# Will this change to a Trainium2 kernel pass its check?

The kernel runs 3 model parts in a row (electra, cnx2, lstm) on the 8 cores of one Trainium2 chip. It is written with Tile and Bass and kept as a source tree under src/, which a build step joins into one file. The check builds it, runs it in the instruction-level simulator with the race detector on, and compares the outputs with a reference. The source before the change passes.

## The change

~~~diff
--- a/src/common/stream.py
+++ b/src/common/stream.py
@@ -1,10 +1,9 @@
-from src.common.order import follow
 RING = 24
 class Stream:
     def __init__(self, kit):
         self.kit, self.turn = kit, 0
         self.ring = [kit.tc.alloc_semaphore(f"stream{i}") for i in range(RING)]
-    def load(self, queue, tile, parts, after=None):
+    def load(self, queue, tile, parts):
         if queue == "pool":
             for dst, src in parts:
                 self.kit.nc.gpsimd.dma_start(out=dst, in_=src)
@@ -12,14 +11,12 @@
         tc, engine = self.kit.tc, {"sp": self.kit.nc.sync, "act": self.kit.nc.scalar}[queue]
         sem = self.ring[self.turn % RING]
         self.turn += 1
-        with tc.tile_critical(name=f"load{self.turn}", done={(sem, 16 * len(parts)): [tile]}) as section:
+        with tc.tile_critical(name=f"load{self.turn}", done={(sem, 16 * len(parts)): [tile]}):
             for dst, src in parts:
                 engine.dma_start(out=dst, in_=src).then_inc(sem, 16)
-        if after is not None:
-            follow(self.kit, section, after.ins, "a load that should not run beside an exchange")
     def hold(self, sign):
         self.kit.nc.sync.dma_start(out=self.kit.held[:], in_=sign)
-    def run(self, loads, after=None):
+    def run(self, loads):
         for queue, tile, parts in loads:
-            self.load(queue, tile, parts, after)
+            self.load(queue, tile, parts)
 
--- a/src/electra/out.py
+++ b/src/electra/out.py
@@ -2,4 +2,6 @@
 def send(kit, ex):
     y0 = kit.y0
     ex.gather((kit.y0_d[FIRST:, :], y0[HALO : HALO + MAIN, :], "R p d -> S (R p) d"), (kit.y0_d[0:FIRST, :], y0[WINDOW:OWN, :], "R p d -> S (R p) d"))
+def store(kit):
+    kit.store(kit.outs[0], kit.y0_d)
 
--- a/src/lstm/leave.py
+++ b/src/lstm/leave.py
@@ -5,7 +5,9 @@
 def landing(kit, c):
     if c is CHUNKS[-1]:
         return kit.y1T_in[0 : c.rows].rearrange("p r a t -> p (r a t)")[:, 0:DIM]
-    return kit.part_in1[0 : c.rows, :] if c is CHUNKS[-2] else c.tile(kit, "y2_d")
+    if c is CHUNKS[-2]:
+        return kit.hT_in0[0 : c.rows].rearrange("p r k i -> p (r k i)")[:, 0:DIM]
+    return c.tile(kit, "y2_d")
 def total(kit, psum, ex, c):
     nc, parts, y2 = kit.nc, c.parts(kit), c.tile(kit, "y2_")
     ps = psum.tile([P, 512], F32, name="y2_ps", tag="one")
--- a/src/lstm/load.py
+++ b/src/lstm/load.py
@@ -30,11 +30,8 @@
 def feed_forward(kit):
     one = kit.ins["lstm_w_mup"].rearrange("(r c) n -> c r n", c=CELLS)
     two = one[P:CELLS, :, :].rearrange("p (j h) n -> h p j n", h=2)
-    up = [(kit.w_mup[:, 2 * i : 2 * i + 2, :], one[0:P, 2 * i : 2 * i + 2, :]) for i in range(4)]
-    up += [(kit.w_mup[i * GROUP : (i + 1) * GROUP, 8:K, :], two[i]) for i in range(2)]
-    src = kit.ins["lstm_w_mdown"].rearrange("(k p) n -> p k n", p=P)
-    down = [(kit.w_mdown[:, :, i * 384 : (i + 1) * 384], src[:, :, i * 384 : (i + 1) * 384]) for i in range(4)]
-    return [("sp", kit.w_mup, [part]) for part in up] + [("sp", kit.w_mdown, [part]) for part in down]
+    up = [(kit.w_mup[:, 0:8, :], one[0:P])] + [(kit.w_mup[i * GROUP : (i + 1) * GROUP, 8:K, :], two[i]) for i in range(2)]
+    return [("sp", kit.w_mup, up), ("sp", kit.w_mdown, [(kit.w_mdown[:], kit.ins["lstm_w_mdown"].rearrange("(k p) n -> p k n", p=P))])]
 def residual(kit, c):
     src, dst = kit.y1_d[c.start : c.start + c.rows, :].rearrange("p (r c) -> p r c", c=CELLS)[:, rows(kit.pid % 4, 1), :], c.tile(kit, "x_cols")
     if not c.narrow:
--- a/src/lstm/pipeline.py
+++ b/src/lstm/pipeline.py
@@ -1,34 +1,32 @@
 from src.common import warm
 from src.common.order import follow
-from src.lstm import gates, leave, load, mlp, norm, project, step
+from src.lstm import gates, leave, mlp, norm, project, step
 from src.lstm.chunks import CHUNKS
 from src.lstm.config import FILL, STEPS
 GAPS = {
-    0: [("fill", 1, 0), ("load", 0), ("load", 1)], 1: [("fill", 1, 1), ("load", 2), ("load", 3)], 2: [("fill", 2, 0), ("prepare", 0), ("load", 4), ("load", 5)],
-    3: [("fill", 2, 1), ("prepare", 1), ("load", 6), ("old", 0, 0)], 4: [("project", 0), ("load", 7), ("old", 0, 1)],
-    5: [("fill", 3, 0), ("norm", 0), ("load", 8), ("old", 0, 2)], 6: [("turn", 0), ("fill", 3, 1), ("load", 9), ("old", 0, 3)],
-    7: [("up", 0), ("old", 1, 0)], 8: [("project", 1), ("down", 0, 0), ("old", 1, 1)], 9: [("down", 0, 1), ("down", 0, 2), ("norm", 1), ("old", 1, 2)],
-    10: [("turn", 1), ("total", 0), ("prepare", 2), ("prepare", 3), ("old", 1, 3)], 11: [("project", 2)],
+    0: [("fill", 1, 0)], 1: [("fill", 1, 1)], 2: [("fill", 2, 0), ("prepare", 0), ("old", 0)], 3: [("fill", 2, 1), ("prepare", 1), ("old", 1)],
+    4: [("project", 0), ("old", 2)], 5: [("fill", 3, 0), ("norm", 0), ("old", 3)], 6: [("turn", 0), ("fill", 3, 1)], 7: [("up", 0)],
+    8: [("project", 1), ("down", 0, 0)], 9: [("down", 0, 1), ("down", 0, 2), ("norm", 1)], 10: [("turn", 1), ("prepare", 2), ("prepare", 3)],
+    11: [("project", 2), ("up", 1)],
 }
 TAIL = [
-    ("project", 3), ("up", 1), ("store", 0), ("norm", 2), ("down", 1, 0), ("turn", 2), ("norm", 3), ("down", 1, 1), ("down", 1, 2), ("turn", 3), ("up", 2),
-    ("total", 1), ("down", 2, 0), ("down", 2, 1), ("down", 2, 2), ("up", 3), ("down", 3), ("store", 1), ("total", 2), ("total", 3), ("store", 2), ("store", 3),
+    ("project", 3), ("norm", 2), ("down", 1, 0), ("turn", 2), ("norm", 3), ("down", 1, 1), ("down", 1, 2), ("total", 0), ("turn", 3), ("up", 2),
+    ("down", 2, 0), ("down", 2, 1), ("down", 2, 2), ("up", 3), ("down", 3), ("total", 1), ("store", 0), ("total", 2), ("total", 3),
+    ("store", 1), ("store", 2), ("store", 3),
 ]
 class Pipeline:
-    def __init__(self, kit, work, psum, ex, stream):
-        self.kit, self.work, self.psum, self.ex, self.stream = kit, work, psum, ex, stream
+    def __init__(self, kit, work, psum, ex):
+        self.kit, self.work, self.psum, self.ex = kit, work, psum, ex
         self.gates, self.began = {}, None
     def fill(self, q, g):
         if q not in self.gates:
             self.gates[q] = gates.open_fill(self.psum)
         gates.fill(self.kit, self.gates[q], q, g)
-    def old(self, i, quarter):
-        out, src = self.kit.outs[i], (self.kit.y0_d, self.kit.y1_d)[i]
+    def old(self, quarter):
+        out, src = self.kit.outs[1], self.kit.y1_d
         rows = out.shape[0] // 4
         part = slice(quarter * rows, (quarter + 1) * rows)
         follow(self.kit, self.kit.store(out[part, :], src[part, :]).ins, self.began.ins, "no state is on its way")
-    def load(self, i):
-        self.stream.run([load.feed_forward(self.kit)[i]], after=self.began)
     def prepare(self, q):
         project.prepare(self.kit, self.psum, CHUNKS[q])
     def project(self, q):
--- a/src/schedule.py
+++ b/src/schedule.py
@@ -49,8 +49,8 @@
     attention.run(kit, work, psum)
     psum.use(one=[0, 1, 2, 3, 4, 5, 6])
     mix.send(kit, ex)
-    stream.hold(kit.mix_in[0:1, 0, 0:16])
-    stream.run(electra_load.last(kit) + cnx2_load.first(kit) + own)
+    stream.hold(kit.mix_out[0:1, 0, 0:16])
+    stream.run(electra_load.last(kit) + cnx2_load.first(kit) + own + lstm_load.back(kit, 2, 3))
     for c in columns[1:]:
         c.turn(psum)
     taps.build(kit, 0, range(3))
@@ -59,7 +59,7 @@
     ffn.up(kit, psum)
     taps.build(kit, 0, range(3, 6))
     ffn.down(kit, work, psum)
-    stream.run(cnx2_load.rest(kit))
+    stream.run(cnx2_load.rest(kit) + lstm_load.drive(kit, 0))
 def second_layer(kit, ex, work, psum, stream):
     nc = kit.nc
     psum.use(one=[0, 1, 2], sum=[3, 6], two=[4], small=[6])
@@ -69,6 +69,11 @@
         conv.run(half)
     for b in range(BLOCKS):
         send(kit, work, psum, ex, b, conv)
+        stream.hold(kit.tile(f"h_out{b}")[0:1, 5, 0:16])
+        if b == 0:
+            stream.run(lstm_load.drive(kit, 1, 2, 3) + lstm_load.projection(kit))
+        else:
+            electra_out.store(kit)
         if b == 0:
             enter.residual(kit, 0, kit.taken0, 0, WINDOW, masked=True)
             taps.build(kit, 1, range(2))
@@ -81,9 +86,10 @@
                 tables.vectors(kit, psum, n)
         warm.spin(kit, psum, 6)
         up.run(kit, work, psum, b)
-        stream.hold(kit.tile(f"hid{b}")[0:1, 0, 0:16])
-        stream.run(lstm_load.drive(kit, 2, 3) + lstm_load.projection(kit) if b else lstm_load.back(kit, 2, 3))
         down.partial(kit, work, psum, ex, b, None if b else lambda: electra_out.send(kit, ex))
+        if b == 0:
+            stream.hold(kit.y_out0[0:1, 0, 5, HALO : HALO + 16])
+            stream.run(lstm_load.feed_forward(kit))
         if b == 0:
             taps.build(kit, 1, range(3, 5))
             taps.build(kit, 1, range(5, 6), nc.scalar)
@@ -98,13 +104,10 @@
                 conv.run(half)
             else:
                 cnx2_out.turned(kit, ex, half)
-        if b == 0:
-            stream.hold(kit.u1[0:1, 5, 0:16])
-            stream.run(lstm_load.drive(kit, 0, 1))
     cnx2_out.rows(kit, psum, ex)
 def third_layer(kit, ex, work, psum, stream):
     psum.use(gates_a=[0, 1], gates_b=[2, 3], one=[4, 5, 6])
     for c in CHUNKS:
         stream.run(lstm_load.residual(kit, c))
-    Pipeline(kit, work, psum, ex, stream).run()
+    Pipeline(kit, work, psum, ex).run()
 
~~~

## Review

The change moves weight loads, changes the tiles used by stream.hold, and makes hT_in0 the landing of the chunk before the last. In which order does src/schedule.py run the stages that surround the moved loads and holds?

~~~text
$ cat -n src/schedule.py | sed -n '1,80p'
1	from concourse import bass, mybir
2	from src.common import consts, warm, zone
3	from src.common.arena import Arena
4	from src.common.exchange import Exchange
5	from src.common.kit import BF, Kit
6	from src.common.psum import Banks
7	from src.common.stream import Stream
8	from src.electra import attention, ffn, load as electra_load, mix, out as electra_out, plan as electra_plan, qkv
9	from src.cnx2 import down, enter, load as cnx2_load, out as cnx2_out, plan as cnx2_plan, taps, up
10	from src.cnx2.config import BLOCKS, HALO, HALVES, KD, MAIN, WINDOW
11	from src.cnx2.conv import Conv, send
12	from src.lstm import load as lstm_load, plan as lstm_plan, start, tables
13	from src.electra.config import HEAD, OWN
14	from src.lstm import gates
15	from src.lstm.chunks import CHUNKS, LANDING, PIECES
16	from src.lstm.config import DIM, KIN, TRAIL
17	from src.lstm.pipeline import Pipeline
18	ENGINES = {getattr(mybir.EngineType, x) for x in ("PE", "Activation", "DVE", "Pool", "SP")}
19	def run(tc, ins, outs):
20	    kit = Kit(tc, ins, outs)
21	    ex = Exchange(kit, 48)
22	    with tc.tile_pool(name="arena", bufs=1) as pool, tc.tile_pool(name="work", bufs=2) as work, tc.tile_pool(name="banks", bufs=1, space=bass.MemoryType.PSUM) as banks:
23	        kit.sb = Arena(pool, consts.buffers() + electra_plan.buffers() + cnx2_plan.buffers() + lstm_plan.buffers())
24	        psum = Banks(banks)
25	        zone.lay_out(kit, heads=HEAD, own=OWN, blocks=KD * MAIN, width=KD * WINDOW, trail=TRAIL)
26	        ex.landing("zone", "size_in0", "size_in1", "y1T_in")
27	        ex.landing(*[f"part_in{i}" for i in set(LANDING)], *[f"{name}{c.q}" for c in CHUNKS for name in ("o_in", "hT_in")])
28	        ex.landing_in_dram("y0_d", [640, 512], BF)
29	        ex.landing_in_dram("y1_d", [384, 768], BF)
30	        for c in CHUNKS[:-2]:
31	            ex.landing_in_dram(f"y2_d{c.q}", [c.rows, DIM], BF)
32	        with ex.open(), tc.manual_schedule(engines=ENGINES):
33	            stream = Stream(kit)
34	            first_layer(kit, ex, work, psum, stream)
35	            second_layer(kit, ex, work, psum, stream)
36	            third_layer(kit, ex, work, psum, stream)
37	def first_layer(kit, ex, work, psum, stream):
38	    stream.run(electra_load.first(kit))
39	    consts.build(kit)
40	    psum.use(one=[0, 1, 2, 3, 4, 5, 6])
41	    warm.spin(kit, psum, 8)
42	    columns = [electra_load.vectors(kit), cnx2_load.vectors(kit), lstm_load.vectors(kit)]
43	    stream.run(columns[0].loads("act"))
44	    everyones, own = lstm_load.small(kit)
45	    stream.run(columns[1].loads("pool") + columns[2].loads("pool"))
46	    stream.run(electra_load.own_rows(kit) + electra_load.rest(kit) + cnx2_load.gains(kit) + everyones + lstm_load.back(kit, 0, 1))
47	    qkv.run(kit, psum)
48	    psum.use(two=[0, 2], mix=[4], low=[6], high=[7])
49	    attention.run(kit, work, psum)
50	    psum.use(one=[0, 1, 2, 3, 4, 5, 6])
51	    mix.send(kit, ex)
52	    stream.hold(kit.mix_in[0:1, 0, 0:16])
53	    stream.run(electra_load.last(kit) + cnx2_load.first(kit) + own)
54	    for c in columns[1:]:
55	        c.turn(psum)
56	    taps.build(kit, 0, range(3))
57	    warm.spin(kit, psum, 6)
58	    mix.run(kit, work, psum)
59	    ffn.up(kit, psum)
60	    taps.build(kit, 0, range(3, 6))
61	    ffn.down(kit, work, psum)
62	    stream.run(cnx2_load.rest(kit))
63	def second_layer(kit, ex, work, psum, stream):
64	    nc = kit.nc
65	    psum.use(one=[0, 1, 2], sum=[3, 6], two=[4], small=[6])
66	    enter.run(kit, psum)
67	    conv = Conv(kit, psum, 0)
68	    for half in HALVES:
69	        conv.run(half)
70	    for b in range(BLOCKS):
71	        send(kit, work, psum, ex, b, conv)
72	        if b == 0:
73	            enter.residual(kit, 0, kit.taken0, 0, WINDOW, masked=True)
74	            taps.build(kit, 1, range(2))
75	            taps.build(kit, 1, range(2, 3), nc.scalar)
76	        else:
77	            down.keep_full(kit, 0, totals)
78	            enter.residual(kit, 1, [kit.x1_full[:, a, :] for a in range(KD)], HALO, MAIN)
79	            for n in PIECES:
80	                tables.build(kit, work, psum, n)
~~~

Those lines show that ex.landing registers hT_in per chunk and part_in per LANDING, that mix.send precedes the first hold, and that send per block precedes the residual. Which order edges does src/lstm/pipeline.py set around the loads and old copies?

~~~text
$ cat -n src/lstm/pipeline.py | sed -n '1,58p'
1	from src.common import warm
2	from src.common.order import follow
3	from src.lstm import gates, leave, load, mlp, norm, project, step
4	from src.lstm.chunks import CHUNKS
5	from src.lstm.config import FILL, STEPS
6	GAPS = {
7	    0: [("fill", 1, 0), ("load", 0), ("load", 1)], 1: [("fill", 1, 1), ("load", 2), ("load", 3)], 2: [("fill", 2, 0), ("prepare", 0), ("load", 4), ("load", 5)],
8	    3: [("fill", 2, 1), ("prepare", 1), ("load", 6), ("old", 0, 0)], 4: [("project", 0), ("load", 7), ("old", 0, 1)],
9	    5: [("fill", 3, 0), ("norm", 0), ("load", 8), ("old", 0, 2)], 6: [("turn", 0), ("fill", 3, 1), ("load", 9), ("old", 0, 3)],
10	    7: [("up", 0), ("old", 1, 0)], 8: [("project", 1), ("down", 0, 0), ("old", 1, 1)], 9: [("down", 0, 1), ("down", 0, 2), ("norm", 1), ("old", 1, 2)],
11	    10: [("turn", 1), ("total", 0), ("prepare", 2), ("prepare", 3), ("old", 1, 3)], 11: [("project", 2)],
12	}
13	TAIL = [
14	    ("project", 3), ("up", 1), ("store", 0), ("norm", 2), ("down", 1, 0), ("turn", 2), ("norm", 3), ("down", 1, 1), ("down", 1, 2), ("turn", 3), ("up", 2),
15	    ("total", 1), ("down", 2, 0), ("down", 2, 1), ("down", 2, 2), ("up", 3), ("down", 3), ("store", 1), ("total", 2), ("total", 3), ("store", 2), ("store", 3),
16	]
17	class Pipeline:
18	    def __init__(self, kit, work, psum, ex, stream):
19	        self.kit, self.work, self.psum, self.ex, self.stream = kit, work, psum, ex, stream
20	        self.gates, self.began = {}, None
21	    def fill(self, q, g):
22	        if q not in self.gates:
23	            self.gates[q] = gates.open_fill(self.psum)
24	        gates.fill(self.kit, self.gates[q], q, g)
25	    def old(self, i, quarter):
26	        out, src = self.kit.outs[i], (self.kit.y0_d, self.kit.y1_d)[i]
27	        rows = out.shape[0] // 4
28	        part = slice(quarter * rows, (quarter + 1) * rows)
29	        follow(self.kit, self.kit.store(out[part, :], src[part, :]).ins, self.began.ins, "no state is on its way")
30	    def load(self, i):
31	        self.stream.run([load.feed_forward(self.kit)[i]], after=self.began)
32	    def prepare(self, q):
33	        project.prepare(self.kit, self.psum, CHUNKS[q])
34	    def project(self, q):
35	        project.run(self.kit, self.psum, self.ex, CHUNKS[q])
36	    def norm(self, q):
37	        norm.run(self.kit, self.work, self.psum, CHUNKS[q])
38	    def turn(self, q):
39	        norm.turned(self.kit, self.psum, self.ex, CHUNKS[q])
40	    def up(self, q):
41	        mlp.up(self.kit, self.psum, CHUNKS[q])
42	    def down(self, q, *third):
43	        (mlp.down if third else mlp.down_at_once)(self.kit, self.psum, self.ex, CHUNKS[q], *third)
44	    def total(self, q):
45	        leave.total(self.kit, self.psum, self.ex, CHUNKS[q])
46	    def store(self, q):
47	        leave.store(self.kit, CHUNKS[q])
48	    def run(self):
49	        warm.spin(self.kit, self.psum, 10)
50	        for g in range(2):
51	            self.fill(0, g)
52	        for i in range(STEPS):
53	            self.began = step.run(self.kit, self.work, self.ex, self.gates[i // FILL], i)
54	            self.emit(GAPS[i])
55	        self.emit(TAIL)
56	    def emit(self, items):
57	        for name, *args in items:
58	            getattr(self, name)(*args)
~~~

What does src/lstm/leave.py reduce, send and read at each landing, and what does the moved landing of the chunk before the last replace?

~~~text
$ cat -n src/lstm/leave.py | sed -n '1,19p'
1	from src.common.kit import ALU, F32, P
2	from src.lstm import tables
3	from src.lstm.chunks import CHUNKS
4	from src.lstm.config import CELLS, DIM
5	def landing(kit, c):
6	    if c is CHUNKS[-1]:
7	        return kit.y1T_in[0 : c.rows].rearrange("p r a t -> p (r a t)")[:, 0:DIM]
8	    return kit.part_in1[0 : c.rows, :] if c is CHUNKS[-2] else c.tile(kit, "y2_d")
9	def total(kit, psum, ex, c):
10	    nc, parts, y2 = kit.nc, c.parts(kit), c.tile(kit, "y2_")
11	    ps = psum.tile([P, 512], F32, name="y2_ps", tag="one")
12	    out = ps[0 : c.rows, 0:CELLS]
13	    nc.tensor.matmul(out, lhsT=kit.tile(f"pick{c.piece}")[:], rhs=kit.norm8[:, 2, :], start=True, stop=False)
14	    for r in range(8):
15	        nc.tensor.matmul(out, lhsT=tables.columns_of(kit, c.piece, r), rhs=parts[:, r * CELLS : (r + 1) * CELLS], start=False, stop=r == 7)
16	    nc.vector.tensor_tensor(y2[:], out, c.tile(kit, "o_in")[:], ALU.add)
17	    ex.gather((landing(kit, c), y2[:], "R (g i) c -> S (R i) (g c)", dict(i=c.piece)))
18	def store(kit, c):
19	    kit.store(kit.outs[2][c.start : c.start + c.rows, :], landing(kit, c))
~~~

How does src/common/exchange.py make its exchanges wait, and which semaphores does it count?

~~~text
$ cat -n src/common/exchange.py | sed -n '1,25p'
1	from contextlib import contextmanager
2	from src.common.kit import CORES
3	GROUP = [list(range(CORES))]
4	class Exchange:
5	    def __init__(self, kit, sems):
6	        self.kit, self.count, self.landings, self.cc = kit, sems, [], None
7	    def landing(self, *names):
8	        self.landings += [self.kit.sb[name] for name in names]
9	    def landing_in_dram(self, name, shape, dtype):
10	        self.kit.t[name] = self.kit.nc.dram_tensor(name, shape, dtype, addr_space="Shared")[:, :]
11	        self.landings.append(self.kit.t[name])
12	    @contextmanager
13	    def open(self):
14	        with self.kit.tc.collective(replica_groups=GROUP, shared_outs=[x[:] for x in self.landings], sems=self.count) as cc:
15	            self.cc, self.free = cc, list(cc.sems)
16	            yield
17	    def _send(self, parts, form):
18	        sem, total = self.free.pop(0), 0
19	        for out, src, pattern, *sizes in parts:
20	            total += self.cc.remote_dma_broadcast_einops(out, src, remote_sem=sem, sizes=sizes[0] if sizes else None, **{form: pattern})
21	        self.cc.wait_inc(sem, total, acquire=[part[0] for part in parts])
22	    def gather(self, *parts):
23	        self._send(parts, "repeat")
24	    def scatter(self, *parts):
25	        self._send(parts, "rearrange")
~~~

How do the chunks, CHUNKS and LANDING in src/lstm/chunks.py fix rows, pieces and the part_in tile of each chunk?

~~~text
$ cat -n src/lstm/chunks.py | sed -n '1,17p'
1	from src.lstm.config import BATCH
2	class Chunk:
3	    def __init__(self, q, first, steps):
4	        self.q, self.first, self.steps = q, first, steps
5	        self.rows = steps * BATCH
6	        self.piece = self.rows // 8
7	        self.start = first * BATCH
8	    def parts(self, kit):
9	        return kit.tile(f"part_in{LANDING[self.q]}")[0 : self.rows, :]
10	    @property
11	    def narrow(self):
12	        return self.rows == BATCH
13	    def tile(self, kit, name):
14	        return kit.tile(f"{name}{self.q}")
15	CHUNKS = [Chunk(q, first, steps) for q, (first, steps) in enumerate(((0, 4), (4, 4), (8, 3), (11, 1)))]
16	LANDING = (0, 1, 2, 0)
17	PIECES = sorted({c.piece for c in CHUNKS})
~~~

Those files and the diff show that LANDING gives chunks 0 and 3 the same part_in0, that chunk 2 now lands in hT_in0, and that each exchange takes its own semaphore. The open hazards are the hold regions and the landing reuse. Where does src/cnx2/down.py write y_out0 in relation to the new hold that follows down.partial, and what does it send?

~~~text
$ cat -n src/cnx2/down.py | sed -n '1,53p'
1	from src.common.kit import ALU, F32, P
2	from src.cnx2 import grn
3	from src.cnx2.config import HALO, HALVES, KD, KH, MAIN, ROWS, WIDTHS, WINDOW
4	def product(kit, psum, b, hid, a, tag):
5	    ps = psum.tile([P, 512], F32, name=f"c_down_{tag}", tag=tag)
6	    for k in range(KH):
7	        kit.nc.tensor.matmul(ps[:, 0:ROWS], lhsT=kit.tile(f"c_w_down{b}")[:, k, a * P : (a + 1) * P], rhs=hid[:, k, :], start=k == 0, stop=k == KH - 1)
8	    return ps[:, 0:ROWS]
9	def landing(kit, b):
10	    return kit.y_in[:, 0 : 8 * KD * WIDTHS[b]].rearrange("p (r a t) -> p r a t", r=8, a=KD)
11	def edges(kit, b):
12	    out = kit.tile(f"y_out{b}")
13	    kit.nc.gpsimd.memset(out[:, 0, :, 0:HALO], 0.0)
14	    kit.nc.gpsimd.memset(out[:, 7, :, WINDOW - HALO :], 0.0)
15	def partial(kit, work, psum, ex, b, afterwards=None):
16	    nc, plain, out = kit.nc, kit.plain, kit.tile(f"y_out{b}")
17	    lo = (WIDTHS[b] - MAIN) // 2
18	    size = grn.sizes(kit, work, b)
19	    if lo:
20	        edges(kit, b)
21	    for a in range(KD):
22	        nc.scalar.copy(plain[:, a, :], product(kit, psum, b, kit.tile(f"hid{b}"), a, "one"))
23	        if a == 1:
24	            grn.send(kit, psum, ex, b, size)
25	    by_core = lambda x: x.rearrange("p (s t) -> p s t", t=MAIN)
26	    for half in HALVES:
27	        for a in range(half.start, half.stop):
28	            ps = product(kit, psum, b, kit.tile(f"scaled{b}"), a, "one")
29	            if a == 0:
30	                inverse = grn.inverse(kit, work, psum, b)
31	            nc.vector.scalar_tensor_tensor(out[:, :, a, lo : lo + MAIN], by_core(ps), inverse[:], by_core(plain[:, a, :]), ALU.mult, ALU.add)
32	        if lo:
33	            nc.scalar.copy(out[:, 1:8, half, 0:lo], out[:, 0:7, half, MAIN : MAIN + lo])
34	            nc.vector.tensor_copy(out[:, 0:7, half, lo + MAIN :], out[:, 1:8, half, lo : 2 * lo])
35	        ex.scatter((landing(kit, b)[:, :, half, :], out[:, :, half, :], "R p S a t -> S p R a t"))
36	    if afterwards:
37	        afterwards()
38	def reduce(kit, psum, b):
39	    nc, width = kit.nc, WIDTHS[b]
40	    parts, xb, low, totals = landing(kit, b), kit.tile(f"xb{b}"), kit.tile(f"u{b + 1}"), []
41	    kit.t[f"taken{b + 1}"] = [low[:, a, :] for a in range(KD)]
42	    for half in HALVES:
43	        ps = psum.tile([P, 512], F32, name="sum_ps", tag="sum")
44	        total = ps[:, 0 : KD // 2 * width].rearrange("p (a t) -> p a t", t=width)
45	        for r in range(8):
46	            nc.tensor.matmul(total, lhsT=kit.ident[:], rhs=parts[:, r, half, :], start=r == 0, stop=r == 7)
47	        totals += [total[:, i, :] for i in range(KD // 2)]
48	        for a in range(half.start, half.stop):
49	            nc.vector.scalar_tensor_tensor(low[:, a, :], totals[a], kit.c_col(f"ls{b}", a), xb[:, a, :], ALU.mult, ALU.add)
50	        yield half, totals
51	def keep_full(kit, b, totals):
52	    for a in range(KD):
53	        kit.nc.vector.scalar_tensor_tensor(kit.x1_full[:, a, :], totals[a], kit.c_col(f"ls{b}", a), kit.tile(f"xb{b}")[:, a, :], ALU.mult, ALU.add)
~~~

Does send in src/cnx2/conv.py write row 0, index 5 of the h_out tile before the new hold reads it?

~~~text
$ cat -n src/cnx2/conv.py | sed -n '1,23p'
1	from src.common.kit import BF, F32, P
2	from src.common.norms import row_norm
3	from src.common.turns import turn
4	from src.cnx2.config import DIM, EPS, HALVES, KD, MAIN, TAPS
5	class Conv:
6	    def __init__(self, kit, psum, b):
7	        self.kit, self.b = kit, b
8	        self.ps = psum.tile([P, 1024], F32, name="conv_ps", tag="two")
9	    def run(self, half):
10	        taken, diag = self.kit.tile(f"taken{self.b}"), self.kit.tile(f"diag{self.b}")
11	        for a in range(half.start, half.stop):
12	            for j in range(TAPS):
13	                out = self.ps[0:MAIN, a * P : (a + 1) * P]
14	                self.kit.nc.tensor.matmul(out, lhsT=taken[a][:, j : j + MAIN], rhs=diag[:, a, j, :], start=j == 0, stop=j == TAPS - 1)
15	def send(kit, work, psum, ex, b, conv):
16	    nc, out = kit.nc, kit.tile(f"h_out{b}")
17	    h = work.tile([MAIN, DIM], BF, name="c_h")
18	    row_norm(kit, work, h[:], conv.ps[0:MAIN, 0:DIM], kit.tile(f"c_g_a{b}")[:], kit.tile(f"c_b_a{b}")[:], EPS, DIM // 2)
19	    for i, half in enumerate(HALVES):
20	        ps = turn(kit, psum, h[:, half.start * P : half.stop * P], KD // 2)
21	        copy = nc.scalar.copy if i else nc.vector.tensor_copy
22	        copy(out[:, half, :], ps)
23	        ex.gather((kit.h_in[:, :, half, :], out[:, half, :], "R p a t -> S p R a t"))
~~~

src/cnx2/conv.py lines 18 to 23 and src/cnx2/down.py lines 31 to 34 write h_out and y_out before the new holds follow. What does src/lstm/mlp.py read from hT_in0 and where does it send part_out, given the new landing of chunk 2 in hT_in0?

~~~text
$ cat -n src/lstm/mlp.py | sed -n '1,32p'
1	from src.common.kit import ACT, F32, P
2	from src.lstm.config import BATCH, DIM, K, KH, THIRDS
3	WIDTH = 512
4	def up(kit, psum, c):
5	    nc, h, hid = kit.nc, c.tile(kit, "hT_in"), c.tile(kit, "m_hid")
6	    for m in range(KH):
7	        ps = psum.tile([P, 512], F32, name="mup_ps", tag="one")
8	        out = ps[:, 0 : c.rows].rearrange("p (s i) -> p s i", i=c.piece)
9	        for k in range(K):
10	            nc.tensor.matmul(out, lhsT=kit.w_mup[:, k, m * P : (m + 1) * P], rhs=h[:, :, k, :], start=k == 0, stop=k == K - 1)
11	        nc.scalar.activation(hid[:, m, :], ps[:, 0 : c.rows], ACT.Relu, bias=kit.l_col("b_mup", m), scale=1.0)
12	def down(kit, psum, ex, c, n):
13	    nc, hid, part = kit.nc, c.tile(kit, "m_hid"), c.tile(kit, "part_out")
14	    ps = psum.tile([P, 512], F32, name="mdown_ps", tag="one")
15	    for k in range(KH):
16	        nc.tensor.matmul(ps[0 : c.rows, :], lhsT=hid[:, k, :], rhs=kit.w_mdown[:, k, n * WIDTH : (n + 1) * WIDTH], start=k == 0, stop=k == KH - 1)
17	    copy = nc.vector.tensor_copy if n % 2 else nc.scalar.copy
18	    copy(part[0 : c.rows, n * WIDTH : (n + 1) * WIDTH], ps[0 : c.rows, :])
19	    if n == THIRDS - 1:
20	        ex.scatter((c.parts(kit), part[0 : c.rows, :], "R (S i) c -> S (R i) c", dict(i=c.piece)))
21	def down_at_once(kit, psum, ex, c):
22	    nc, hid, part = kit.nc, c.tile(kit, "m_hid"), c.tile(kit, "part_out")
23	    rows, half = slice(0, THIRDS * BATCH), WIDTH // 2
24	    for i in range(2):
25	        ps = psum.tile([P, 512], F32, name="mdown_ps", tag="one")
26	        for k in range(KH):
27	            for n in range(THIRDS):
28	                lo = n * WIDTH + i * half
29	                nc.tensor.matmul(ps[n * BATCH : (n + 1) * BATCH, 0:half], lhsT=hid[:, k, :], rhs=kit.w_mdown[:, k, lo : lo + half], start=k == 0, stop=k == KH - 1)
30	        copy = nc.scalar.copy if i else nc.vector.tensor_copy
31	        copy(part[rows, i * half : (i + 1) * half], ps[rows, 0:half])
32	    ex.scatter((c.parts(kit), part[rows, 0:WIDTH], "R (n S i) c -> S (R i) (n c)", dict(n=THIRDS, i=c.piece)))
~~~

New hazard: up(1) now stands between project(2) and project(3). Does prepare in src/lstm/project.py open a "one" bank that project uses later?

~~~text
$ cat -n src/lstm/project.py | sed -n '1,28p'
1	from src.common.kit import ALU, F32, P
2	from src.lstm.config import BATCH, CELLS, K, THIRDS, state_column
3	def tiles(c):
4	    if c.narrow:
5	        width = CELLS // THIRDS
6	        return [(c.first, slice(j * width, (j + 1) * width)) for j in range(THIRDS)]
7	    return [(c.first + st, slice(0, CELLS)) for st in range(c.steps)]
8	def band(i):
9	    return slice(i * BATCH, (i + 1) * BATCH)
10	def extent(c):
11	    return slice(0, len(tiles(c)) * BATCH), slice(0, CELLS // THIRDS if c.narrow else CELLS)
12	def prepare(kit, psum, c):
13	    parts, width = extent(c)
14	    ps = psum.tile([P, 512], F32, name="proj_ps", tag="one")
15	    for i, (_, cols) in enumerate(tiles(c)):
16	        kit.nc.tensor.matmul(ps[band(i), width], lhsT=kit.ones_row[:, 0:BATCH], rhs=kit.l_b_o[:, cols], start=True, stop=True)
17	    kit.nc.vector.tensor_tensor(c.tile(kit, "rest")[parts, width], ps[parts, width], c.tile(kit, "x_cols")[parts, width], ALU.add)
18	def run(kit, psum, ex, c):
19	    nc, (parts, width) = kit.nc, extent(c)
20	    out = c.tile(kit, "o_out")[parts, width]
21	    ps = psum.tile([P, 512], F32, name="proj_ps", tag="one")
22	    for k in range(K):
23	        at = state_column(k)
24	        for i, (step, cols) in enumerate(tiles(c)):
25	            nc.tensor.matmul(ps[band(i), width], lhsT=kit.trail[:, step, at : at + BATCH], rhs=kit.l_w_o[:, k, cols], start=k == 0, stop=k == K - 1)
26	    nc.vector.tensor_tensor(out, ps[parts, width], c.tile(kit, "rest")[parts, width], ALU.add)
27	    form, sizes = ("R (n S i) c -> S (R i) (n c)", dict(n=THIRDS, i=c.piece)) if c.narrow else ("R (S i) c -> S (R i) c", dict(i=c.piece))
28	    ex.scatter((c.tile(kit, "o_in")[:], out, form, sizes))
~~~

src/lstm/project.py lines 14 to 17 use a "one" tile inside prepare and keep no bank. Which "one" tiles do norm.run and norm.turned in src/lstm/norm.py open, and is PE the engine that orders total(0) before turn(3)?

~~~text
$ cat -n src/lstm/norm.py | sed -n '1,30p'
1	from src.common.kit import ALU, BF, F32, P
2	from src.lstm.config import CELLS, EPS, GROUP
3	def run(kit, work, psum, c):
4	    nc, v, vectors, n = kit.nc, c.tile(kit, "o_in"), kit.tile(f"vectors{c.piece}"), c.rows
5	    tile = lambda name, m: work.tile([P, m], F32, name=name)[0:n, :]
6	    six, mv, both, var = tile("n_stats", 6), tile("n_mv", 2), tile("n_both", 2), tile("n_var", 1)
7	    nc.vector.bn_stats(six, v[:])
8	    nc.vector.bn_aggr(mv, six)
9	    nc.vector.scalar_tensor_tensor(mv[:, 1:2], mv[:, 0:1], mv[:, 0:1], mv[:, 1:2], ALU.mult, ALU.add)
10	    ps = psum.tile([P, 512], F32, name="n_ps", tag="one")
11	    nc.tensor.matmul(ps[0:n, 0:2], lhsT=kit.tile(f"mean{c.piece}")[:], rhs=mv, start=True, stop=True)
12	    nc.vector.tensor_copy(both, ps[0:n, 0:2])
13	    nc.vector.scalar_tensor_tensor(var, both[:, 0:1], both[:, 0:1], both[:, 1:2], ALU.mult, ALU.subtract)
14	    nc.vector.tensor_scalar(var, var, -1.0, EPS, ALU.mult, ALU.add)
15	    nc.gpsimd.tensor_tensor(var, var, kit.minus_half[0:n, :], ALU.pow)
16	    mid, h = tile("n_mid", CELLS), c.tile(kit, "normed")[:]
17	    nc.vector.scalar_tensor_tensor(mid, v[:], both[:, 0:1], vectors[:, 0, :], ALU.subtract, ALU.mult)
18	    nc.vector.scalar_tensor_tensor(h, mid, var, vectors[:, 1, :], ALU.mult, ALU.add)
19	def turned(kit, psum, ex, c):
20	    nc, n, h, out = kit.nc, c.rows, c.tile(kit, "normed"), c.tile(kit, "hT_out")
21	    ident = kit.ident[0:n, 0:n]
22	    ps = psum.tile([P, 1024], BF, name="turn_ps", tag="one")
23	    nc.tensor.transpose(ps[:, 0:n], h[:, 0:P], ident)
24	    for half in range(2):
25	        nc.tensor.transpose(ps[half * GROUP : (half + 1) * GROUP, P : P + n], h[:, P:CELLS], ident)
26	    nc.vector.tensor_copy(out[:, 0:8, :].rearrange("p r i -> p (r i)"), ps[:, 0:n])
27	    for half in range(2):
28	        part = slice(half * GROUP, (half + 1) * GROUP)
29	        nc.vector.tensor_copy(out[part, 8:12, :], ps[part, P : P + n].rearrange("p (j h i) -> p j h i", h=2, i=c.piece)[:, :, half, :])
30	    ex.gather((c.tile(kit, "hT_in")[:], out[:], "R p k i -> S p R k i"))
~~~

norm.py lines 23 to 25 put turn's transposes on PE, and the changed TAIL emits total(0) before turn(3). Open: does src/electra/attention.py write mix_out at row 0, index 0, columns 0 to 15 before the hold?

~~~text
$ cat -n src/electra/attention.py | sed -n '18,59p'
18	        nc.scalar.activation(p[:], ps[:, 0:ROWS], ACT.Exp, bias=low[:], scale=1.0, accum_out=total[:])
19	        self.p[i], self.total[i] = p, total
20	    def normalized(self, i):
21	        kit, nc, p = self.kit, self.kit.nc, self.p[i]
22	        share = self.work.tile([P, 1], F32, name="p_share")
23	        nc.vector.reciprocal(share[:], self.total[i][:])
24	        nc.vector.tensor_scalar(p[:], p[:], share[:], None, ALU.mult)
25	        self.turned[i] = turn(kit, self.psum, p[:, 0 : SPLIT * P], SPLIT, tag="low"), turn(kit, self.psum, p[:, SPLIT * P :], TILES - SPLIT, tag="high")
26	    def evacuated(self, i):
27	        kit, cols, (low, high) = self.kit, slice(i * P, (i + 1) * P), self.turned[i]
28	        kit.nc.scalar.copy(kit.pT[:, 0:SPLIT, cols], low)
29	        kit.nc.vector.tensor_copy(kit.pT[:, SPLIT:, cols], high)
30	    def mixed(self, i, mix):
31	        kit, cols = self.kit, slice(i * P, (i + 1) * P)
32	        for j in range(TILES):
33	            kit.nc.tensor.matmul(mix[0:HEAD, cols], lhsT=kit.v[:, j, :], rhs=kit.pT[:, j, cols], start=j == 0, stop=j == TILES - 1)
34	    def run(self):
35	        mix = self.psum.tile([P, 1024], F32, name="mix_ps", tag="mix")
36	        self.scores(0)
37	        for step in range(TILES + 2):
38	            if step + 1 < TILES:
39	                self.scores(step + 1)
40	            if step == 0:
41	                qkv.values(self.kit, self.psum)
42	            if step < TILES:
43	                self.exponentials(step)
44	            if step >= 2:
45	                self.evacuated(step - 2)
46	            if 0 <= step - 1 < TILES:
47	                self.normalized(step - 1)
48	            if step >= 2:
49	                self.mixed(step - 2, mix)
50	        return mix
51	def run(kit, work, psum):
52	    nc, out = kit.nc, kit.mix_out
53	    nc.gpsimd.memset(out[:, 7, WINDOW - HALO : WINDOW], 0.0)
54	    mix = Attention(kit, work, psum).run()
55	    by_core = lambda lo, n, width: mix[0:HEAD, lo : lo + n * width].rearrange("e (s w) -> e s w", w=width)
56	    nc.vector.tensor_copy(out[:, :, HALO : HALO + MAIN], by_core(FIRST, 8, MAIN))
57	    nc.scalar.copy(out[:, :, WINDOW:OWN], by_core(0, 8, EXTRA))
58	    nc.scalar.copy(out[:, :, 0:HALO], by_core(FIRST - HALO, 8, MAIN)[:, :, 0:HALO])
59	    nc.vector.tensor_copy(out[:, 0:7, WINDOW - HALO : WINDOW], by_core(FIRST + MAIN, 7, MAIN)[:, :, 0:HALO])
~~~

src/electra/attention.py lines 56 to 58 write mix_out columns 0 to 15 at index 0. The shape of outs[0] was not read.

## Verdict

1. The change moves weight loads earlier, merges feed_forward into two sections, changes the hold signs, reorders total and up, and lands chunk 2 in hT_in0.
2. Holds: attention.py 56-58, conv.py 22 and down.py 31 write the signs before the holds.
3. hT_in0, weighing most: total(1) now follows down(3), so part_in1 could not receive total(2). hT_in0 is read by up(0) (mlp.py 10) on PE, ahead of down(2) there; each total(2) needs every core's down(2).
4. part_in0 (chunks 0 and 3): total(0) precedes turn(3) on PE (norm.py 23-25); down(3) needs up(3), which needs every core's turn(3).
5. PSUM: up(1) between projects uses "one"; prepare ends with its add into rest (project.py 17), so no bank stays open.
6. Store order: store(outs[0]) follows electra_out.send in emission, and every core runs the same order, so no cycle is seen. The shape of outs[0] was not read; likely 640 by 512.

Forecast: passes.

## The check

~~~text
tile_stack_electra_cnx2_lstm.py: 46 modules, 1230 lines
Relative error of output 0 in the simulator: 3.222e-03
Relative error of output 1 in the simulator: 4.461e-03
Relative error of output 2 in the simulator: 5.401e-03
1 passed
~~~

## What the pass rests on

The check passed: outputs differ from the reference by 3.222e-03, 4.461e-03 and 5.401e-03, which confirms the verdict without showing its cause. The choice tested is hT_in0 in src/lstm/leave.py. Does the changed kernel fail if chunk 2 lands in part_in1 again while total(1) stays behind down(3)?

The landing of chunk 2 in hT_in0 guards part_in1. In the changed TAIL, total(1) stands behind down(3), and total(2) follows. A core can send total(2) once every core's down(2) parts have arrived, and down(2) precedes total(1) on each core. With part_in1 as landing, a fast core's gather can write into a slower core's part_in1 while that core's PE still reads the chunk 1 parts there in total(1). No exchange between the cores was read that orders these two, so the race detector should report the pair.

~~~diff
--- a/src/lstm/leave.py
+++ b/src/lstm/leave.py
@@ -6,7 +6,7 @@
     if c is CHUNKS[-1]:
         return kit.y1T_in[0 : c.rows].rearrange("p r a t -> p (r a t)")[:, 0:DIM]
     if c is CHUNKS[-2]:
-        return kit.hT_in0[0 : c.rows].rearrange("p r k i -> p (r k i)")[:, 0:DIM]
+        return kit.part_in1[0 : c.rows, :]
     return c.tile(kit, "y2_d")
 def total(kit, psum, ex, c):
     nc, parts, y2 = kit.nc, c.parts(kit), c.tile(kit, "y2_")
~~~

The build should succeed and the run should stop with a RaceCondition on part_in1 between the PE matmul of total(1) on one core and the remote write of total(2) from another core.

~~~text
tile_stack_electra_cnx2_lstm.py: 46 modules, 1230 lines
E   concourse.bass_interp.WorkerRaceCondition: Worker process crashed during simulation: 2 (exit code 1), 3 (exit code 1), 4 (exit code 1), 5 (exit code 1), 6 (exit code 1), 7 (exit code 1), 8 (exit code 1)
E   Worker 2 raised bass_rust.RaceCondition: Multi-core race on part_in1_108: prior op issued by core 1, current op issued by core 0 (detected on core 1)
E   WRITE(part_in1_108) without proper synchronization with prior op READ(part_in1_108) which is core 1 PE instruction #3938, but this WRITE is only synchronized with core 1 PE instructions through #3826.
E   Prior Instruction I-3356 :  PE Matmult wait:S[DMAHOSTGEN1_88]>=208 out=[dt.float32@y2_ps_3354_set:[[512, 128], [1, 192]]] in=[dt.bfloat16@part_in1_108_set:[[1536, 128], [1, 192]], dt.bfloat16@spread16_1270_set+112:[[240, 128], [1, 128]]] start_tensor_calc=False stop_tensor_calc=False tile_size=(128, 128) tile_position=(0, 0) ldweights=False  layer=timed_kernel
E   Current Instruction I-3380 :  PL RemoteDMABroadcastHostgenTriggerAnt wait:S[DVE_88]>=335 out=[dt.bfloat16@part_in1_108_set:[[1536, 96], [1, 1536]]] in=[dt.bfloat16@y2_2_3368_set:[[192, 96], [1, 192]]] contiguous_bytes=384 remote_sem=142 remote_sem_name=collective_41_88 local_sem_update=SyncUpdate(sync_type='semaphore', id=191, ant_name='DMAHOSTGEN3_88', update_mode='sem-add-imm', update_value=16, update_reg=None) src_stride_d=0 src_stride_i=3145728 src_stride_j=262144 dst_stride_s=3145728 dst_stride_i=384 dst_stride_j=262144 dim_i=8 dim_j=12 dst_shared=False cce=0 cce_dtype=0 replica_group_size=8 port_peer_only=False  layer=timed_kernel
E   Prior READ AP: PhysicalAccessPattern(ap=[[1536, 128], [1, 192]], offset=0, dtype=dt.bfloat16, dynamic_ap_info=None, memref='part_in1_108', memsetref='part_in1_108_set', shape_register=None, bass_ap=None)
E   Current WRITE AP: PhysicalAccessPattern(ap=[[1536, 12], [192, 8], [1, 192]], offset=0, dtype=dt.bfloat16, dynamic_ap_info=None, memref='part_in1_108', memsetref='part_in1_108_set', shape_register=None, bass_ap=None)
E   Shadow view of prior READ:2308
E   Shadow view of current WRITE:2336
E   Prior Instruction Traceback:
E     File "test_sim_stack_electra_cnx2_lstm.py", line 1161, in test_tile_stack_electra_cnx2_lstm
E       _rtest()
E     File "test_sim_stack_electra_cnx2_lstm.py", line 867, in test_tile_stack_electra_cnx2_lstm
E       _ret = tile_stack_electra_cnx2_lstm_kernel(tc, ins, outs)
E     File "src/main.py:6, in tile_stack_electra_cnx2_lstm_kernel
E       schedule__run(tc, ins, outs)
E     File "src/schedule.py:36, in schedule__run
E       schedule__third_layer(kit, ex, work, psum, stream)
E     File "src/schedule.py:112, in schedule__third_layer
E       lstm_pipeline__Pipeline(kit, work, psum, ex).run()
E     File "src/lstm/pipeline.py:53, in run
E       self.emit(lstm_pipeline__TAIL)
E     File "src/lstm/pipeline.py:56, in emit
E       getattr(self, name)(*args)
E     File "src/lstm/pipeline.py:43, in total
E       lstm_leave__total(self.kit, self.psum, self.ex, lstm_chunks__CHUNKS[q])
E     File "src/lstm/leave.py:17, in lstm_leave__total
E       nc.tensor.matmul(out, lhsT=lstm_tables__columns_of(kit, c.piece, r), rhs=parts[:, r * lstm_config__CELLS : (r + 1) * lstm_config__CELLS], start=False, stop=r == 7)
E   Current Instruction Traceback:
E     File "test_sim_stack_electra_cnx2_lstm.py", line 1161, in test_tile_stack_electra_cnx2_lstm
E       _rtest()
E     File "test_sim_stack_electra_cnx2_lstm.py", line 867, in test_tile_stack_electra_cnx2_lstm
E       _ret = tile_stack_electra_cnx2_lstm_kernel(tc, ins, outs)
E     File "src/main.py:6, in tile_stack_electra_cnx2_lstm_kernel
E       schedule__run(tc, ins, outs)
E     File "src/schedule.py:36, in schedule__run
E       schedule__third_layer(kit, ex, work, psum, stream)
E     File "src/schedule.py:112, in schedule__third_layer
E       lstm_pipeline__Pipeline(kit, work, psum, ex).run()
E     File "src/lstm/pipeline.py:53, in run
...
E       trigger = self.tc.nc.gpsimd.remote_dma_broadcast_einops(
E     File "concourse/bass.py", line 830, in remote_dma_broadcast_einops
E   (The other workers' errors are in this exception's `raised`, and on stderr.)
1 failed
~~~

## Why

In the changed TAIL of src/lstm/pipeline.py, total(1) stands behind down(3) and before total(2). total(2) gathers into the landing of chunk 2, which src/lstm/leave.py now places in hT_in0. The PE matmuls of up(0) in src/lstm/mlp.py read hT_in0, and up(0) is emitted before down(2), whose scatter from every core feeds total(2). The changed kernel passed. With part_in1 as landing again, the run stopped with RaceCondition: core 0's broadcast from y2_2 into part_in1 was not synchronized with core 1's PE matmul of total(1). The runs do not isolate the moved loads, the new holds or the position of total(0).

Here the landing of total(2) held where its PE reader was emitted before down(2) (total(1) for part_in1 in the source before, up(0) for hT_in0), and failed where total(1) read part_in1 after down(2).

Read before the verdict: src/schedule.py:1-80, src/lstm/pipeline.py:1-58, src/lstm/leave.py:1-19, src/common/exchange.py:1-25, src/lstm/chunks.py:1-17, src/cnx2/down.py:1-53, src/cnx2/conv.py:1-23, src/lstm/mlp.py:1-32, src/lstm/project.py:1-28, src/lstm/norm.py:1-30, src/electra/attention.py:18-59.
